# Will this change to a Trainium2 kernel pass its check?

The kernel runs 4 model parts in a row (moonenc, mixerb, ret350, qwenmoe) on the 8 cores of one Trainium2 chip. It is written with Tile and Bass and kept as a source tree under src/, which a build step joins into one file. The check builds it, runs it in the instruction-level simulator with the race detector on, and compares the outputs with a reference. The source before the change passes.

## The change

~~~diff
--- a/src/common/stream.py
+++ b/src/common/stream.py
@@ -7,7 +7,7 @@
     return [(whole, whole[:, w * i : w * i + w], src[:, w * i : w * i + w]) for i in range(n)]
 def columns(whole, src, width):
     return [(whole, whole[:, :, at : at + width], src[:, :, at : at + width]) for at in range(0, whole.shape[2], width)]
-def issue(k, engine, loads, after=None):
+def issue(k, engine, loads, after=None, landed=None):
     at, first = 0, k.streamed
     if after is not None:
         early.take(k, writes=[x for i, (x, _, _) in enumerate(loads) if all(x is not y for y, _, _ in loads[:i])], engine=engine)
@@ -18,7 +18,7 @@
             n += 1
         done = {(k.ring[(first + i) % RING], 16): [loads[at][0]] for i in range(at, n)}
         if after is not None and at == 0:
-            early.take(k, writes=[k.sent[after]], engine=engine)
+            early.take(k, [landed] if landed is not None else (), [k.sent[after]], engine=engine)
         with k.tc.tile_critical(name=f"load{first + at}", done=done):
             for i in range(at, n):
                 engine.dma_start(out=loads[i][1], in_=loads[i][2]).then_inc(k.ring[(first + i) % RING], 16)
--- a/src/mixerb/channels.py
+++ b/src/mixerb/channels.py
@@ -14,7 +14,7 @@
     start(k, t)
     for b in range(NB):
         nc.tensor.matmul(halves(a)[b // 3][:, b % 3], z[:, b * 128 : b * 128 + 128], eye, start=False, stop=False, skip_group_check=True)
-    for n, wait in ((2, (s.dve, 1)), (1, (s.dve, 2)), (1, (s.dve, 3)), (1, (s.dve, 5)), (1, (s.pool, 1))):
+    for n, wait in ((3, (s.dve, 1)), (2, (s.dve, 2)), (2, (s.dve, 3)), (2, (s.dve, 5)), (1, (s.pool, 1))):
         nc.tensor.wait_ge(*wait)
         warm.fill(k, n, 0)
     nc.tensor.wait_ge(s.dve, 6)
@@ -78,20 +78,16 @@
                 lhs, rhs = t["w_c0down"][:, m, b * 128 : b * 128 + 128], t["mhid"][:, m // 6, m % 6]
                 mm = nc.tensor.matmul(outs[j][:, b % 3], lhs, rhs, start=False, stop=m == FB - 1, skip_group_check=True)
         mm.then_inc(s.pe, 1)
-    nc.vector.wait_ge(s.pe, 1)
-    nc.vector.tensor_copy(t["y1T0"], outs[0][:, :, main]).then_inc(s.dve, 1)
-    nc.vector.tensor_copy(t["y1U0"], outs[0][:, :, rest]).then_inc(s.dve, 1)
-    nc.scalar.wait_ge(s.pe, 2)
-    nc.scalar.copy(t["y1T1"], outs[1][:, :, main]).then_inc(s.act, 1)
-    nc.scalar.copy(t["y1U1"], outs[1][:, :, rest]).then_inc(s.act, 1)
     done[s.pe, 2] = [t["mhid"], t["w_c0down"], a.pairs[3][:]]
-    done[s.dve, 1], done[s.dve, 2] = [t["y1T0"]], [t["y1U0"], a.pairs[3][:]]
-    done[s.act, 1], done[s.act, 2] = [t["y1T1"]], [t["y1U1"], a.pairs[3][:]]
+    for j in range(2):
+        nc.scalar.wait_ge(s.pe, j + 1)
+        for i, (n, at) in enumerate((("y1T", main), ("y1U", rest))):
+            nc.scalar.copy(t[f"{n}{j}"], outs[j][:, :, at]).then_inc(s.act, 1)
+            done[s.act, 2 * j + i + 1] = [t[f"{n}{j}"]] + [a.pairs[3][:]] * (i == j == 1)
 def rows(k, s, y, t, done, first):
     nc, a, (pe, act) = k.nc, k.arena, first
     ps = a.bank16(1, 0)[0:OWN, 0 : NB * 128]
-    nc.tensor.wait_ge(y.dve, 2)
-    nc.tensor.wait_ge(y.act, 2)
+    nc.tensor.wait_ge(y.act, 4)
     for n, at in (("y1T", slice(0, MAIN)), ("y1U", slice(MAIN, OWN))):
         for b in range(NB):
             mm = nc.tensor.transpose(ps[at, b * 128 : b * 128 + 128], t[f"{n}{b // 3}"][:, b % 3, :], k.c["ident"])
--- a/src/mixerb/tokens.py
+++ b/src/mixerb/tokens.py
@@ -1,4 +1,4 @@
-from src.common import early
+from src.common import early, warm
 from src.common.types import ACT
 from src.mixerb.config import CH, OWN, TB
 def run(k, s, t):
@@ -16,6 +16,7 @@
             mm.then_inc(s.pe, 1)
             nc.scalar.wait_ge(s.pe, m + 1)
             nc.scalar.activation(t["u"][:, m, :], out, ACT.Gelu_apprx_tanh).then_inc(s.act, 1)
+        warm.fill(k, 2, 3)
         for half in range(2):
             for r in range(4 * half, 4 * half + 4):
                 out = zps[half][:, (r % 4) * CH : (r % 4) * CH + CH]
@@ -24,6 +25,7 @@
                         nc.tensor.wait_ge(s.act, m + 1)
                     mm = nc.tensor.matmul(out, t["w_td0"][:, m, r, :], t["u"][:, m, :], start=r % 4 == 0 and m == 0, stop=m == TB - 1, skip_group_check=True)
             mm.then_inc(s.pe, 1)
+        warm.fill(k, 2, 3).then_inc(s.pe, 1)
         nc.vector.wait_ge(s.pe, 4)
         nc.vector.tensor_copy(t["z"][:, 0 : 4 * CH], zps[0]).then_inc(s.dve, 1)
         nc.scalar.wait_ge(s.pe, 5)
@@ -31,6 +33,7 @@
         done[s.pe, 3] = [t["b_tu0"], t["w_tu0"], t["h_all"], k.c["ident"]]
         done[s.act, 3] = [t["u"], a.pairs[0][:], a.pairs[2][:]]
         done[s.pe, 5] = [t["u"], t["w_td0"], *(p[:] for p in a.pairs[0:3])]
+        done[s.pe, 6] = [k.c["zeros"], a.pairs[3][:]]
         done[s.dve, 1] = [t["z"], a.pairs[1][:]]
         done[s.act, 4] = [t["z"], a.pairs[1][:]]
 
--- a/src/moonenc/run.py
+++ b/src/moonenc/run.py
@@ -25,7 +25,7 @@
 def rest(k, t, w, i, done, fillers):
     early.take(k, [k.c["minus_half"]], [k.c["mv"]])
     out = output.emit(k, k.ticks[0], t, w, done, fillers)
-    ready = normed.emit(k, k.ticks[1], t, out, t["gain"][:, 1, i, :], done, (k.ticks[0].pe, 2), (3, 0, 2, 1), beside=lambda: ffn.start(k, t, i))
+    ready = normed.emit(k, k.ticks[1], t, out, t["gain"][:, 1, i, :], done, (k.ticks[0].pe, 2), (4, 0, 3, 2), beside=lambda: ffn.start(k, t, i))
     return ffn.emit(k, k.ticks[2], t, w, i, done, ready), (k.ticks[2].pe, 4)
 def layer_to_layer(k, t, w, w_next, fillers):
     with ticks.section(k, "encoder") as done:
--- a/src/qwenmoe/attention.py
+++ b/src/qwenmoe/attention.py
@@ -10,6 +10,8 @@
     nc, a = k.nc, k.arena
     ps = [a.bank(i // 2, i % 2)[:, 0 : 128 * (u + 1)] for i, (_, u) in enumerate(UNITS)]
     flips = [a.bank16(*at)[:, 0 : 128 * (u + 1)].rearrange("p (c q) -> p c q", q=128) for at, (_, u) in zip(((2, 0), (2, 1), (0, 0), (0, 1)), UNITS)]
+    project.values(k, j, t, 0)
+    project.keep(k, j, t, 0)
     nc.tensor.wait_ge(j.dve, 25)
     for i, (h, u) in enumerate(UNITS):
         scores(nc, k, t, ps[i], h, u).then_inc(s.pe, 1)
@@ -18,13 +20,11 @@
         total, rstd, bias = t["qsum"][:, i : i + 1], t["qrs"][:, u : u + 1], t["nm"][:, 4 + i : 5 + i]
         nc.gpsimd.wait_ge(s.dve, i + 1)
         nc.gpsimd.tensor_tensor(bias, t["nm"][:, i : i + 1], rstd, op=ALU.mult).then_inc(s.pool, 1)
-        if i == 3:
-            project.keep(k, j, t, 0)
         nc.scalar.wait_ge(s.pool, i + 1)
         nc.scalar.activation(p(t, i), ps[i], ACT.Exp, bias=bias, scale=rstd, accum_out=total).then_inc(s.act, 1)
+    project.values(k, j, t, 1)
     project.keep(k, j, t, 1)
     for u in range(2):
-        project.values(k, j, t, u)
         for i in (2 * u, 2 * u + 1):
             norm(nc, s, t, i)
             flip(nc, k, s, t, flips, i)
--- a/src/qwenmoe/project.py
+++ b/src/qwenmoe/project.py
@@ -57,6 +57,7 @@
     mm.then_inc(s.pe, 1)
 def keep(k, s, t, u):
     k.nc.scalar.wait_ge(s.pe, 4 + u)
+    k.nc.scalar.wait_ge(s.dve, 13)
     k.nc.scalar.activation(t["qv"][:, u, :], k.arena.bank(3, u)[:, 0:COLS], ACT.Copy, scale=t["qrs"][:, u : u + 1]).then_inc(s.act, 1)
 def turn(nc, s, t, ps, out, tables, pe, dve):
     c, sn = tables
--- a/src/ret350/rows.py
+++ b/src/ret350/rows.py
@@ -4,8 +4,8 @@
 def emit(k, s, y, t, y1T, done):
     nc, a = k.nc, k.arena
     sq, ps, each = t["sq"], a.bank(0, 0)[0:1, 0:OWN], NB // 2
-    for j, ready in enumerate((y.dve, y.act)):
-        nc.vector.wait_ge(ready, 1)
+    for j in range(2):
+        nc.vector.wait_ge(y.act, 2 * j + 1)
         nc.vector.tensor_tensor(sq[:, each * j : each * j + each], y1T[j], y1T[j], op=ALU.mult).then_inc(s.dve, 1)
     nc.tensor.wait_ge(s.dve, 2)
     for b in range(RB):
--- a/src/schedule.py
+++ b/src/schedule.py
@@ -58,7 +58,7 @@
         moonenc_load.tables(k, me)
         ret350_load.gaps(k, rt)
         warm.run(k, 11, 3)
-        stream.issue(k, nc.sync, l0[6:], after="qkv0")
+        stream.issue(k, nc.sync, l0[6:], after="qkv0", landed=layers[0]["qkv_all"])
         moonenc_load.biases(k, me)
         columns.load(k, nc.sync, k.rows_of_columns)
         columns.load_own(k, nc.sync, k.rows_of_columns[columns.ROWS - 1 : columns.ROWS], k.ins["mixerb_b_td0"], own)
~~~

## Review

The diff moves values(0) and keep(0) of project ahead of the score loop in src/qwenmoe/attention.py, puts values(1) right before keep(1) behind that loop, and adds a wait on dve 13 in keep. This look asks what the whole attention section orders on each engine: where values, keep, scores and flips stand, and which semaphore counts their waits use.

~~~text
$ cat -n src/qwenmoe/attention.py | sed -n '1,75p'
1	from src.common import transposes
2	from src.common.types import ACT, ALU, AX
3	from src.qwenmoe import project
4	from src.qwenmoe.config import HEADS
5	UNITS = [(h, u) for u in range(2) for h in range(HEADS)]
6	P_READY = (6, 8, 12, 14)
7	FLIPPED = (5, 6, 8, 9)
8	MIXED = ((10, 7), (18, 10))
9	def emit(k, s, j, t, done):
10	    nc, a = k.nc, k.arena
11	    ps = [a.bank(i // 2, i % 2)[:, 0 : 128 * (u + 1)] for i, (_, u) in enumerate(UNITS)]
12	    flips = [a.bank16(*at)[:, 0 : 128 * (u + 1)].rearrange("p (c q) -> p c q", q=128) for at, (_, u) in zip(((2, 0), (2, 1), (0, 0), (0, 1)), UNITS)]
13	    nc.tensor.wait_ge(j.dve, 25)
14	    for i, (h, u) in enumerate(UNITS):
15	        scores(nc, k, t, ps[i], h, u).then_inc(s.pe, 1)
16	        nc.vector.wait_ge(s.pe, i + 1)
17	        nc.vector.tensor_reduce(t["nm"][:, i : i + 1], ps[i], axis=AX.X, op=ALU.max, negate=True).then_inc(s.dve, 1)
18	        total, rstd, bias = t["qsum"][:, i : i + 1], t["qrs"][:, u : u + 1], t["nm"][:, 4 + i : 5 + i]
19	        nc.gpsimd.wait_ge(s.dve, i + 1)
20	        nc.gpsimd.tensor_tensor(bias, t["nm"][:, i : i + 1], rstd, op=ALU.mult).then_inc(s.pool, 1)
21	        if i == 3:
22	            project.keep(k, j, t, 0)
23	        nc.scalar.wait_ge(s.pool, i + 1)
24	        nc.scalar.activation(p(t, i), ps[i], ACT.Exp, bias=bias, scale=rstd, accum_out=total).then_inc(s.act, 1)
25	    project.keep(k, j, t, 1)
26	    for u in range(2):
27	        project.values(k, j, t, u)
28	        for i in (2 * u, 2 * u + 1):
29	            norm(nc, s, t, i)
30	            flip(nc, k, s, t, flips, i)
31	        for i in (2 * u, 2 * u + 1):
32	            copy(nc, s, t, flips, i)
33	        nc.tensor.wait_ge(j.act, 7 + u)
34	        mix(nc, a, s, t, u)
35	        nc.scalar.wait_ge(s.pe, MIXED[u][1])
36	        nc.scalar.copy(t[f"mix{u}"], a.bank(3, u)[:, 0 : HEADS * 128]).then_inc(s.act, 1)
37	    done[s.act, 5] = [t["mix0"]]
38	    done[s.pool, 4] = [t["nm"], t["qrs"]]
39	    done[s.act, 6] = [t["nm"], t["qrs"], t["p"], t["qsum"], t["mix1"], *(x[:] for x in a.pairs)]
40	    done[s.pe, 10] = [*(t[n] for n in ("qq", "qk2", "mask", "p", "p0", "p1", "qv")), k.c["ident"], *(x[:] for x in a.pairs)]
41	    done[s.dve, 18] = [*(t[n] for n in ("nm", "qsum", "p", "p0", "p1")), *(x[:] for x in a.pairs)]
42	def p(t, i):
43	    return t["p"][:, i, 0 : 128 * (i // 2 + 1)]
44	def scores(nc, k, t, ps, h, u):
45	    rows, n = slice(64 * h, 64 * h + 64), 128 * (u + 1)
46	    for half in range(2):
47	        q, key = t["qq"][rows, half, u * 128 : u * 128 + 128], t["qk2"][rows, half, 0:n]
48	        nc.tensor.matmul(ps, q, key, start=half == 0, stop=False, skip_group_check=True)
49	    return nc.tensor.matmul(ps[:, n - 128 : n], k.c["ident"], t["mask"], start=False, stop=True, skip_group_check=True)
50	def norm(nc, s, t, i):
51	    total = t["qsum"][:, i : i + 1]
52	    nc.vector.wait_ge(s.act, i + 1)
53	    nc.vector.reciprocal(total, total).then_inc(s.dve, 1)
54	    nc.vector.wait_ge(s.dve, P_READY[i] - 1)
55	    nc.vector.tensor_scalar(p(t, i), p(t, i), total, None, op0=ALU.mult).then_inc(s.dve, 1)
56	def flip(nc, k, s, t, flips, i):
57	    nc.tensor.wait_ge(s.dve, P_READY[i])
58	    transposes.blocks(nc, flips[i], p(t, i), k.c["ident"], 128).then_inc(s.pe, 1)
59	def copy(nc, s, t, flips, i):
60	    h, u = UNITS[i]
61	    nc.vector.wait_ge(s.pe, FLIPPED[i])
62	    nc.vector.tensor_copy(t["p0"][:, h, u * 128 : u * 128 + 128], flips[i][:, 0, :]).then_inc(s.dve, 1)
63	    if u == 1:
64	        nc.vector.tensor_copy(t["p1"][:, h, :], flips[i][:, 1, :]).then_inc(s.dve, 1)
65	def mix(nc, a, s, t, u):
66	    nc.tensor.wait_ge(s.dve, MIXED[u][0])
67	    for h in range(HEADS):
68	        out, cols = a.bank(3, u)[:, 128 * h : 128 * h + 128], slice(128 * h, 128 * h + 128)
69	        parts = [(t["qv"][:, 0, cols], t["p0"][:, h, u * 128 : u * 128 + 128])] + [(t["qv"][:, 1, cols], t["p1"][:, h, :])] * u
70	        for i, (v, pT) in enumerate(parts):
71	            mm = nc.tensor.matmul(out, v, pT, start=h == 0 and i == 0, stop=i == u, skip_group_check=True)
72	    mm.then_inc(s.pe, 1)
~~~

The section calls project.keep and project.values with the semaphores j of the projection, while scores and flips count on s; bank (3, u) takes mix(u) at line 68. This look asks which increments of j.pe, j.dve and j.act stand around values and keep, and what bank (3, u) holds before them.

~~~text
$ cat -n src/qwenmoe/project.py | sed -n '1,80p'
1	from src.common import columns, split
2	from src.common.types import ACT, ALU
3	from src.qwenmoe.config import COLS, NB, OWN, TOKENS
4	ON_ACT = (2, 5, 8, 11, 13, 15)
5	def emit(k, s, t, done):
6	    nc, a, gain = k.nc, k.arena, columns.of(k, "q_a")
7	    src = t["n_all"].rearrange("p r (b t) -> p b r t", b=NB)
8	    rstd, inverse, rest = (t["qrow_all"][:, w].rearrange("p r f -> p (r f)") for w in range(3))
9	    spread, by_token = a.bank(0, 0)[:, 0:TOKENS], a.bank(0, 1)[:, 0:2]
10	    ready, counts = [], [0, 0]
11	    for b in range(2 * NB):
12	        act = b in ON_ACT
13	        dst, x, g = t["hv"][:, b].rearrange("p (r t) -> p r t", t=OWN), src[:, b % NB], gain[:, b : b + 1]
14	        if act:
15	            nc.scalar.activation(dst, x, ACT.Copy, scale=g).then_inc(s.act, 1)
16	        else:
17	            nc.vector.tensor_scalar(dst, x, g, None, op0=ALU.mult).then_inc(s.dve, 1)
18	        counts[act] += 1
19	        ready.append((s.act if act else s.dve, counts[act]))
20	    for b in range(2 * NB):
21	        if b == NB:
22	            split.spread(k, spread, rstd, rest)
23	            for u in range(2):
24	                at = slice(128 * u, 128 * u + 128)
25	                mm = split.column(k, by_token[:, u : u + 1], rstd[:, at], rest[:, at], u == 0)
26	            mm.then_inc(s.pe, 1)
27	        nc.tensor.wait_ge(*ready[b])
28	        for half in range(2):
29	            lhs = t["wq"][:, b, 128 * half : 128 * half + 128]
30	            nc.tensor.matmul(a.bank(2, half)[:, 0:TOKENS], lhs, t["hv"][:, b, :], start=b == 0, stop=False)
31	    for half in range(2):
32	        mm = nc.tensor.matmul(a.bank(2, half)[:, 0:TOKENS], t["b_qk"][:, 0, half, :], inverse, start=False, stop=True)
33	    mm.then_inc(s.pe, 1)
34	    for half in range(2):
35	        out = a.bank(1, half)[:, 0:TOKENS]
36	        for b in range(NB):
37	            lhs = t["wf_k"][:, b, 128 * half : 128 * half + 128]
38	            nc.tensor.matmul(out.rearrange("p (r t) -> p r t", t=OWN), lhs, src[:, b], start=b == 0, stop=False)
39	        mm = nc.tensor.matmul(out, t["b_qk"][:, 1, half, :], inverse, start=False, stop=True)
40	    mm.then_inc(s.pe, 1)
41	    nc.vector.wait_ge(s.pe, 1)
42	    for n in ("qcos", "qsin"):
43	        nc.vector.tensor_tensor(t[n + "_k"], t[n], spread, op=ALU.mult).then_inc(s.dve, 1)
44	    nc.vector.tensor_copy(t["qrs"], by_token).then_inc(s.dve, 1)
45	    turn(nc, s, t, a.bank(2), t["qq"], (t["qcos_s"], t["qsin_s"]), 2, 13)
46	    turn(nc, s, t, a.bank(1), t["qk2"], (t["qcos_k"], t["qsin_k"]), 3, 19)
47	    done[s.pe, 3] = [t["wf_k"], t["wq"], t["b_qk"]]
48	    done[s.pe, 5] = [*(t[n] for n in ("n_all", "raw_v", "hv", "b_v", "qrow_all")), k.c["ones"], *(p[:] for p in a.pairs)]
49	    done[s.act, 8] = [t["n_all"], t["hv"], k.c["cols"], t["qv"], t["qrs"], a.pairs[3][:]]
50	    names = ("n_all", "qk2", "qq", "qcos", "qsin", "qcos_s", "qsin_s", "qcos_k", "qsin_k", "qrs", "qta", "qtb", "hv")
51	    done[s.dve, 25] = [*(t[n] for n in names), k.c["cols"], *(a.pairs[i][:] for i in (0, 1, 2))]
52	def values(k, s, t, u):
53	    ps, at = k.arena.bank(3, u)[:, 0:COLS], slice(u * 128, u * 128 + 128)
54	    k.nc.tensor.matmul(ps, t["qrow_all"][:, 1].rearrange("p r f -> p (r f)")[:, at], t["b_v"], start=True, stop=False)
55	    for b in range(2 * NB):
56	        mm = k.nc.tensor.matmul(ps, t["hv"][:, b, at], t["raw_v"][:, b, :], start=False, stop=b == 2 * NB - 1)
57	    mm.then_inc(s.pe, 1)
58	def keep(k, s, t, u):
59	    k.nc.scalar.wait_ge(s.pe, 4 + u)
60	    k.nc.scalar.activation(t["qv"][:, u, :], k.arena.bank(3, u)[:, 0:COLS], ACT.Copy, scale=t["qrs"][:, u : u + 1]).then_inc(s.act, 1)
61	def turn(nc, s, t, ps, out, tables, pe, dve):
62	    c, sn = tables
63	    nc.vector.wait_ge(s.pe, pe)
64	    for half, last in ((0, ALU.subtract), (1, ALU.add)):
65	        nc.vector.wait_ge(s.dve, dve + 3 * half)
66	        nc.vector.tensor_tensor(t["qta"], ps[:, half, 0:TOKENS], c, op=ALU.mult).then_inc(s.dve, 1)
67	        nc.vector.tensor_tensor(t["qtb"], ps[:, 1 - half, 0:TOKENS], sn, op=ALU.mult).then_inc(s.dve, 1)
68	        nc.vector.wait_ge(s.dve, dve + 3 * half + 2)
69	        nc.vector.tensor_tensor(out[:, half, :], t["qta"], t["qtb"], op=last).then_inc(s.dve, 1)
~~~

Lines 12 to 46, with turn at lines 61 to 69, give each j.dve increment; lines 26, 33, 40 and 57 give j.pe counts 1, 2, 3 and then values. The value of NB and the caller were not shown. This look asks for NB, where attention.emit is called, and who declares raw_v, b_v, qrs and qv.

~~~text
$ grep -rnE 'attention\.emit|project\.emit|raw_v|b_v"|early\.take|early\.|^NB|^COLS|"qrs"|"qv"|y\.dve|y\.act|landed|def fill|warm\.fill|stream\.issue|RB =|^OWN' src
src/qwenmoe/config.py:4:OWN = 32
src/qwenmoe/config.py:8:COLS = 256
src/qwenmoe/config.py:9:NB = 8
src/qwenmoe/config.py:15:SPLIT |= {"qwenmoe_" + n: (_ALL,) for n in ("b_q", "b_k", "b_v")}
src/qwenmoe/output.py:12:    early.look(k, 0)
src/qwenmoe/output.py:13:    early.touch(k, t["y3_0"], t["y3_1"])
src/qwenmoe/project.py:44:    nc.vector.tensor_copy(t["qrs"], by_token).then_inc(s.dve, 1)
src/qwenmoe/project.py:48:    done[s.pe, 5] = [*(t[n] for n in ("n_all", "raw_v", "hv", "b_v", "qrow_all")), k.c["ones"], *(p[:] for p in a.pairs)]
src/qwenmoe/project.py:49:    done[s.act, 8] = [t["n_all"], t["hv"], k.c["cols"], t["qv"], t["qrs"], a.pairs[3][:]]
src/qwenmoe/project.py:50:    names = ("n_all", "qk2", "qq", "qcos", "qsin", "qcos_s", "qsin_s", "qcos_k", "qsin_k", "qrs", "qta", "qtb", "hv")
src/qwenmoe/project.py:54:    k.nc.tensor.matmul(ps, t["qrow_all"][:, 1].rearrange("p r f -> p (r f)")[:, at], t["b_v"], start=True, stop=False)
src/qwenmoe/project.py:56:        mm = k.nc.tensor.matmul(ps, t["hv"][:, b, at], t["raw_v"][:, b, :], start=False, stop=b == 2 * NB - 1)
src/qwenmoe/project.py:60:    k.nc.scalar.activation(t["qv"][:, u, :], k.arena.bank(3, u)[:, 0:COLS], ACT.Copy, scale=t["qrs"][:, u : u + 1]).then_inc(s.act, 1)
src/qwenmoe/rows.py:12:    warm.fill(k, 5, 2)
src/qwenmoe/rows.py:24:    warm.fill(k, 2, 2)
src/qwenmoe/plan.py:5:    ("b_v", [1, COLS], BF16),
src/qwenmoe/plan.py:19:    ("qrs", [128, 2], F32),
src/qwenmoe/plan.py:25:    ("qv", [128, 2, COLS], BF16),
src/qwenmoe/plan.py:49:    on = [("raw_q", [128, *RAW], BF16), ("raw_v", [128, *RAW], BF16), ("qw_o", [128, *RAW], BF16)]
src/qwenmoe/run.py:14:        project.emit(k, k.ticks[2], t, done)
src/qwenmoe/run.py:15:        attention.emit(k, k.ticks[4], k.ticks[2], t, done)
src/qwenmoe/run.py:27:    early.take(k, [t[n] for n in ("raw_v", "raw_q", "raw", "qw_o", "wf_k", "wq")], [*pairs, k.c["mv"], t["p"]], engine=k.nc.sync)
src/qwenmoe/attention.py:18:        total, rstd, bias = t["qsum"][:, i : i + 1], t["qrs"][:, u : u + 1], t["nm"][:, 4 + i : 5 + i]
src/qwenmoe/attention.py:38:    done[s.pool, 4] = [t["nm"], t["qrs"]]
src/qwenmoe/attention.py:39:    done[s.act, 6] = [t["nm"], t["qrs"], t["p"], t["qsum"], t["mix1"], *(x[:] for x in a.pairs)]
src/qwenmoe/attention.py:40:    done[s.pe, 10] = [*(t[n] for n in ("qq", "qk2", "mask", "p", "p0", "p1", "qv")), k.c["ident"], *(x[:] for x in a.pairs)]
src/qwenmoe/attention.py:69:        parts = [(t["qv"][:, 0, cols], t["p0"][:, h, u * 128 : u * 128 + 128])] + [(t["qv"][:, 1, cols], t["p1"][:, h, :])] * u
src/qwenmoe/load.py:9:    nc.sync.dma_start(out=t["b_v"], in_=ins["qwenmoe_b_v"].rearrange("(o n) -> o n", o=1))
src/mixerb/tokens.py:9:        early.take(k, [t["w_tu0"], t["w_td0"], t["b_tu0"]])
src/mixerb/config.py:4:OWN = 80
src/mixerb/config.py:11:NB = 6
src/mixerb/channels.py:19:        warm.fill(k, n, 0)
src/mixerb/channels.py:44:    warm.fill(k, 6, 0)
src/mixerb/channels.py:93:    nc.tensor.wait_ge(y.dve, 2)
src/mixerb/channels.py:94:    nc.tensor.wait_ge(y.act, 2)
src/mixerb/run.py:8:    early.look(k, 1)
src/mixerb/run.py:9:    early.look(k, 0, 2, 1, act=True)
src/mixerb/run.py:14:    early.take(k, [t[n] for n in ("w_c0up", "w_c0down", "b_c0up", "b_c0down")], [t[n] for n in ("mhid", "y1T0", "y1T1")])
src/schedule.py:49:        stream.issue(k, nc.sync, l0[0:6])
src/schedule.py:61:        stream.issue(k, nc.sync, l0[6:], after="qkv0")
(91 lines in all)
~~~

NB is 8, so ten vector multiplications, two tables and qrs at line 44 make qrs the 13th j.dve increment. The grep pointed to src/qwenmoe/plan.py for qv, qrs and raw_v. This look asks whether qv, which keep(0) may now write before j.dve 25, shares bytes with a tile still being read.

~~~text
$ cat -n src/qwenmoe/plan.py | sed -n '1,75p'
1	from src.common import arena
2	from src.common.types import BF16, F32
3	from src.qwenmoe.config import COLS, HEADS, NB, OWN, ROT, TOKENS
4	SMALL = [
5	    ("b_v", [1, COLS], BF16),
6	    ("b_qk", [1, 2, 2, 128], BF16),
7	    ("mask", [128, 128], BF16),
8	    ("qtrig", [128, 2, 2, ROT], BF16),
9	    ("qcos", [128, TOKENS], BF16),
10	    ("qsin", [128, TOKENS], BF16),
11	    ("qcos_s", [128, TOKENS], F32),
12	    ("qsin_s", [128, TOKENS], F32),
13	]
14	RAW = [2 * NB, COLS]
15	WORK = [
16	    ("qsq", [128, NB, OWN], BF16),
17	    ("qcol", [OWN, 4], F32),
18	    ("qrow", [1, 3, OWN], BF16),
19	    ("qrs", [128, 2], F32),
20	    ("qcos_k", [128, TOKENS], F32),
21	    ("qsin_k", [128, TOKENS], F32),
22	    ("hv", [128, 2 * NB, TOKENS], BF16),
23	    ("qq", [128, 2, TOKENS], BF16),
24	    ("qk2", [128, 2, TOKENS], BF16),
25	    ("qv", [128, 2, COLS], BF16),
26	    ("nm", [128, 8], F32),
27	    ("qsum", [128, 8], F32),
28	    ("p", [128, 4, TOKENS], BF16),
29	    ("p0", [128, HEADS, TOKENS], BF16),
30	    ("p1", [128, HEADS, 128], BF16),
31	    ("mix0", [128, HEADS * 128], BF16),
32	    ("mix1", [128, HEADS * 128], BF16),
33	    ("res", [128, 2, COLS], BF16),
34	    ("y3_0", [128, COLS], BF16),
35	    ("y3_1", [128, COLS], BF16),
36	]
37	LAND = [
38	    ("n_all", [128, 8, NB * OWN], BF16),
39	    ("mix0_all", [128, 8, HEADS * 128], BF16),
40	    ("mix1_all", [128, 8, HEADS * 128], BF16),
41	    ("y3_0_all", [128, 8, COLS], BF16),
42	    ("y3_1_all", [128, 8, COLS], BF16),
43	]
44	def place(a):
45	    t = a.pack(arena.SMALL_QWENMOE, arena.HAND, SMALL)
46	    tail = arena.SLOT_C + 32768
47	    t |= a.pack(tail, arena.SLAB, [("raw", [128, *RAW], BF16), ("wf_k", [128, NB, COLS], BF16)])
48	    t |= a.pack(arena.WORK + 10240, arena.WORK + 12288, [("ftmp", [128, 2, COLS], F32)])
49	    on = [("raw_q", [128, *RAW], BF16), ("raw_v", [128, *RAW], BF16), ("qw_o", [128, *RAW], BF16)]
50	    t |= a.pack(arena.SLOT_B, arena.SLOT_B + 24576, on)
51	    t |= a.pack(arena.SLOT_B + 24576, arena.SLOT_C, [("wq", [128, *RAW], BF16)])
52	    t |= a.pack(arena.LAND - 5120, arena.LAND, [(n, [128, TOKENS], BF16) for n in ("qta", "qtb")])
53	    t |= a.pack(arena.WORK, arena.LAND - 5120, WORK)
54	    t |= a.pack(arena.LAND, arena.TABLES_RET350, LAND)
55	    t |= a.pack(arena.TABLES_RET350, arena.SLOT_A, [("qrow_all", [1, 3, 8, OWN], BF16)])
56	    return t
~~~

Lines 15 to 56 of the plan pack qv in WORK after qk2, with qta and qtb apart, so no overlap among the tiles of the attention appears. The next hazards from the diff are in src/mixerb/channels.py: which counts of s.act and s.dve do earlier waits use, and does bank 3 of warm.fill stay free?

~~~text
$ cat -n src/mixerb/channels.py | sed -n '1,80p'
1	from src.common import columns, norm, transposes, warm
2	from src.common.consts import pick
3	from src.common.types import ACT, ALU
4	from src.mixerb.config import EPS, FB, GROUPS, MAIN, NB, OWN
5	def normed(k, s, t, done):
6	    nc, a = k.nc, k.arena
7	    x2, gains, biases, bias = t["x2"], columns.of(k, "m_c"), columns.of(k, "mb_c"), columns.of(k, "own")[0:OWN]
8	    flips = [a.bank16(0, j)[:, 0 : 3 * OWN].rearrange("p (b t) -> p b t", t=OWN) for j in range(2)]
9	    z, eye = t["z_all"].rearrange("p r c -> p (r c)"), k.c["ident"][0:OWN, 0:OWN]
10	    nc.vector.scalar_tensor_tensor(x2, z, bias, t["xm"], op0=ALU.add, op1=ALU.add).then_inc(s.dve, 1)
11	    nc.vector.wait_ge(s.dve, 1)
12	    norm.moments(k, s, [x2[:, 0:384], x2[:, 384:768]], EPS, 1)
13	    norm.apply(k, s, x2, t["hm2"], 1)
14	    start(k, t)
15	    for b in range(NB):
16	        nc.tensor.matmul(halves(a)[b // 3][:, b % 3], z[:, b * 128 : b * 128 + 128], eye, start=False, stop=False, skip_group_check=True)
17	    for n, wait in ((2, (s.dve, 1)), (1, (s.dve, 2)), (1, (s.dve, 3)), (1, (s.dve, 5)), (1, (s.pool, 1))):
18	        nc.tensor.wait_ge(*wait)
19	        warm.fill(k, n, 0)
20	    nc.tensor.wait_ge(s.dve, 6)
21	    for j in range(2):
22	        transposes.blocks(nc, flips[j], t["hm2"][:, 384 * j : 384 * j + 384], k.c["ident"], 128).then_inc(s.pe, 1)
23	    for b in range(NB):
24	        g, c = gains[:, b : b + 1], biases[:, b : b + 1]
25	        if b < 3:
26	            nc.vector.wait_ge(s.pe, 1)
27	            nc.vector.tensor_scalar(t["hmT"][:, b, :], flips[0][:, b, :], g, c, op0=ALU.mult, op1=ALU.add).then_inc(s.dve, 1)
28	        else:
29	            nc.scalar.wait_ge(s.pe, 2)
30	            nc.scalar.activation(t["hmT"][:, b, :], flips[1][:, b - 3, :], ACT.Identity, bias=c, scale=g).then_inc(s.act, 1)
31	    done[s.dve, 9] = [t["z_all"], t["xm"], x2, k.c["stats"], k.c["mv"], k.c["cols"], t["hm2"], t["hmT"], a.pairs[0][:]]
32	    done[s.act, 3] = [t["hmT"], k.c["cols"], a.pairs[0][:]]
33	    done[s.pool, 1] = [k.c["mv"], k.c["minus_half"]]
34	    done[s.pe, 2] = [*(t[n] for n in ("hm2", "xm", "z_all", "b_c0up", "b_c0down", "b_td")), *(k.c[n] for n in ("ident", "ones", "zeros")), a.pairs[0][:]]
35	def start(k, t):
36	    nc, a = k.nc, k.arena
37	    for g, (lo, hi) in enumerate(GROUPS):
38	        nc.tensor.matmul(hidden(a)[g], t["b_c0up"], pick(k.c, 128, lo, hi, OWN), start=True, stop=False, skip_group_check=True)
39	    for b in range(NB):
40	        out, cols = halves(a)[b // 3][:, b % 3], slice(b * 128, b * 128 + 128)
41	        parts = ((t["xm"][:, cols], k.c["ident"][0:OWN, 0:OWN]), (t["b_c0down"][:, cols], k.c["ones"][0:1, 0:OWN]), (k.c["ones"][0:1, :], t["b_td"]))
42	        for i, (lhs, rhs) in enumerate(parts):
43	            nc.tensor.matmul(out, lhs, rhs, start=b % 3 == 0 and i == 0, stop=False, skip_group_check=True)
44	    warm.fill(k, 6, 0)
45	def hidden(a):
46	    return [a.bank(1 + g // 2, g % 2)[:, 0 : 6 * OWN].rearrange("p (m t) -> p m t", t=OWN) for g in range(4)]
47	def up(k, s, n, t, done):
48	    nc, a = k.nc, k.arena
49	    ready = {b: (n.dve, 7 + b) if b < 3 else (n.act, b - 2) for b in range(NB)}
50	    def product(g, m, b, last):
51	        out, lhs = hidden(a)[g][:, m - GROUPS[g][0]], t["w_c0up"][:, b, m * 128 : m * 128 + 128]
52	        return nc.tensor.matmul(out, lhs, t["hmT"][:, b, :], start=False, stop=last, skip_group_check=True)
53	    for g, (lo, hi) in enumerate(GROUPS):
54	        if g == 0:
55	            for b in (0, 3, 1, 4, 2, 5):
56	                nc.tensor.wait_ge(*ready[b])
57	                for m in range(lo, hi):
58	                    mm = product(g, m, b, b == 5)
59	        else:
60	            for m in range(lo, hi):
61	                for b in range(NB):
62	                    mm = product(g, m, b, b == NB - 1)
63	        mm.then_inc(s.pe, 1)
64	        nc.scalar.wait_ge(s.pe, g + 1)
65	        nc.scalar.activation(t["mhid"][:, g], hidden(a)[g], ACT.Gelu_apprx_tanh).then_inc(s.act, 1)
66	    done[s.pe, 4] = [t["hmT"], t["w_c0up"], a.pairs[1][:], a.pairs[2][:]]
67	    done[s.act, 4] = [t["mhid"], a.pairs[1][:], a.pairs[2][:]]
68	def halves(a):
69	    return [a.bank(3, j)[:, 0 : 3 * OWN].rearrange("p (b t) -> p b t", t=OWN) for j in range(2)]
70	def down(k, s, u, t, done):
71	    nc, a = k.nc, k.arena
72	    outs, main, rest = halves(a), slice(0, MAIN), slice(MAIN, OWN)
73	    for j in range(2):
74	        for m in range(FB):
75	            if j == 0 and m % 6 == 0:
76	                nc.tensor.wait_ge(u.act, m // 6 + 1)
77	            for b in range(3 * j, 3 * j + 3):
78	                lhs, rhs = t["w_c0down"][:, m, b * 128 : b * 128 + 128], t["mhid"][:, m // 6, m % 6]
79	                mm = nc.tensor.matmul(outs[j][:, b % 3], lhs, rhs, start=False, stop=m == FB - 1, skip_group_check=True)
80	        mm.then_inc(s.pe, 1)
~~~

In the neighbouring section of the diff, src/mixerb/tokens.py, warm.fill gets a then_inc on s.pe. This look asks which pairs the section takes, what s.pe counts the waits there use, and what is declared released at each count.

~~~text
$ cat -n src/mixerb/tokens.py | sed -n '1,40p'
1	from src.common import early
2	from src.common.types import ACT
3	from src.mixerb.config import CH, OWN, TB
4	def run(k, s, t):
5	    nc, a = k.nc, k.arena
6	    ups, zps = a.bank(0, 0)[:, 0 : TB * CH], [a.bank(1, half)[0:OWN, 0 : 4 * CH] for half in range(2)]
7	    done = {}
8	    with k.tc.tile_critical(name="mixer_tokens", done=done):
9	        early.take(k, [t["w_tu0"], t["w_td0"], t["b_tu0"]])
10	        for m in range(TB):
11	            out = a.bank(m // 2 * 2, m % 2)[:, 0:CH]
12	            pick = k.c["ident"][0:TB, m : m + 1].to_broadcast([TB, CH])
13	            nc.tensor.matmul(out, t["b_tu0"], pick, start=True, stop=False)
14	            for r in range(8):
15	                mm = nc.tensor.matmul(out, t["w_tu0"][:, r, m * 128 : m * 128 + 128], t["h_all"][:, r, :], start=False, stop=r == 7)
16	            mm.then_inc(s.pe, 1)
17	            nc.scalar.wait_ge(s.pe, m + 1)
18	            nc.scalar.activation(t["u"][:, m, :], out, ACT.Gelu_apprx_tanh).then_inc(s.act, 1)
19	        for half in range(2):
20	            for r in range(4 * half, 4 * half + 4):
21	                out = zps[half][:, (r % 4) * CH : (r % 4) * CH + CH]
22	                for m in range(TB):
23	                    if r == 0:
24	                        nc.tensor.wait_ge(s.act, m + 1)
25	                    mm = nc.tensor.matmul(out, t["w_td0"][:, m, r, :], t["u"][:, m, :], start=r % 4 == 0 and m == 0, stop=m == TB - 1, skip_group_check=True)
26	            mm.then_inc(s.pe, 1)
27	        nc.vector.wait_ge(s.pe, 4)
28	        nc.vector.tensor_copy(t["z"][:, 0 : 4 * CH], zps[0]).then_inc(s.dve, 1)
29	        nc.scalar.wait_ge(s.pe, 5)
30	        nc.scalar.copy(t["z"][:, 4 * CH : 8 * CH], zps[1]).then_inc(s.act, 1)
31	        done[s.pe, 3] = [t["b_tu0"], t["w_tu0"], t["h_all"], k.c["ident"]]
32	        done[s.act, 3] = [t["u"], a.pairs[0][:], a.pairs[2][:]]
33	        done[s.pe, 5] = [t["u"], t["w_td0"], *(p[:] for p in a.pairs[0:3])]
34	        done[s.dve, 1] = [t["z"], a.pairs[1][:]]
35	        done[s.act, 4] = [t["z"], a.pairs[1][:]]
~~~

The down section keeps mhid and pairs[3] on s.pe 2 and pairs[3] on s.act counts; tokens releases pairs 0 to 2 at s.pe 5, and the diff adds pairs[3] and zeros at 6. This look asks what warm.fill returns and writes.

~~~text
$ grep -rnE . src/common/warm.py
1:def run(k, count, pair, half=1):
2:    with k.tc.tile_critical(name="warm", done={(k.warm, 1): [k.c["zeros"], k.arena.pairs[pair][:]]}):
3:        fill(k, count, pair, half).then_inc(k.warm, 1)
4:def fill(k, count, pair, half=1):
5:    moving = k.c["zeros"].unsqueeze(1).to_broadcast([128, 4, 128])
6:    out = k.arena.bank(pair, half).rearrange("p (a b) -> p a b", a=4)
7:    for i in range(count):
8:        mm = k.nc.tensor.matmul(out, k.c["zeros"], moving, start=True, stop=True)
9:    return mm
~~~

warm.fill returns its last matmul at line 9 and writes bank (pair, 1) from zeros, so then_inc on it is valid. Next, y1T0 and y1U0 now come from the scalar engine by the diff. Which lines over src read y1T or y1U, and which ticks do tokens, down and rows receive?

~~~text
$ grep -rnE 'y1T|y1U|down\(k|rows\.emit|rows\(k|channels\.|tokens\.run|ret350_rows|ticks\.section|def (section|take|look|touch)|"qkv_all"|"qkv0"|k\.sent\[' src
src/qwenmoe/run.py:4:    rows.emit(k, k.ticks[1], t, x, done)
src/qwenmoe/run.py:5:def send_rows(k, t, x):
src/qwenmoe/run.py:13:    with ticks.section(k, "qwen_heads") as done:
src/mixerb/plan.py:33:    halves = [(f"{n}{j}", [128, NB // 2, w], BF16) for n, w in (("y1T", MAIN), ("y1U", OWN - MAIN)) for j in range(2)]
src/mixerb/channels.py:70:def down(k, s, u, t, done):
src/mixerb/channels.py:82:    nc.vector.tensor_copy(t["y1T0"], outs[0][:, :, main]).then_inc(s.dve, 1)
src/mixerb/channels.py:83:    nc.vector.tensor_copy(t["y1U0"], outs[0][:, :, rest]).then_inc(s.dve, 1)
src/mixerb/channels.py:85:    nc.scalar.copy(t["y1T1"], outs[1][:, :, main]).then_inc(s.act, 1)
src/mixerb/channels.py:86:    nc.scalar.copy(t["y1U1"], outs[1][:, :, rest]).then_inc(s.act, 1)
src/mixerb/channels.py:88:    done[s.dve, 1], done[s.dve, 2] = [t["y1T0"]], [t["y1U0"], a.pairs[3][:]]
src/mixerb/channels.py:89:    done[s.act, 1], done[s.act, 2] = [t["y1T1"]], [t["y1U1"], a.pairs[3][:]]
src/mixerb/channels.py:90:def rows(k, s, y, t, done, first):
src/mixerb/channels.py:95:    for n, at in (("y1T", slice(0, MAIN)), ("y1U", slice(MAIN, OWN))):
src/mixerb/channels.py:101:    done[s.pe, pe + 1] = [t["y1U0"], t["y1U1"], k.c["ident"], a.pairs[1][:]]
src/mixerb/run.py:5:def send_rows(k, t):
src/mixerb/run.py:10:    tokens.run(k, k.ticks[1], t)
src/mixerb/run.py:13:    channels.normed(k, k.ticks[2], t, done)
src/mixerb/run.py:14:    early.take(k, [t[n] for n in ("w_c0up", "w_c0down", "b_c0up", "b_c0down")], [t[n] for n in ("mhid", "y1T0", "y1T1")])
src/mixerb/run.py:15:    channels.up(k, k.ticks[0], k.ticks[2], t, done)
src/mixerb/run.py:16:def down(k, t, done):
src/mixerb/run.py:17:    channels.down(k, k.ticks[1], k.ticks[0], t, done)
src/mixerb/run.py:19:    channels.rows(k, k.ticks[0], k.ticks[1], t, done, first=(4, 4))
src/schedule.py:36:    landing = [w[n] for w in layers for n in ("qkv_all", "mix_all")] + [mx["h_all"], mx["z_all"], rt["hr0_all"], rt["hr1_all"], rt["po0_all"], rt["po1_all"], rt["ms_all"]]
src/schedule.py:61:        stream.issue(k, nc.sync, l0[6:], after="qkv0")
src/schedule.py:84:        with ticks.section(k, "encoder_mixer") as done:
src/schedule.py:87:            mixerb_rows.emit(k, k.ticks[4], mx, y0, ready, done)
src/schedule.py:89:        mixerb.send_rows(k, mx)
src/schedule.py:90:        ret350_load.pick_rows(k, rt)
src/schedule.py:99:        y1T = [mx["y1T0"], mx["y1T1"]]
src/schedule.py:100:        with ticks.section(k, "mixer_ret") as done:
src/schedule.py:102:            ret350_load.fold_rows(k, k.ticks[3], rt, ("w_k", "w_q", "w_v"), done)
src/schedule.py:103:            mixerb.down(k, mx, done)
src/schedule.py:104:            ret350.rows_out(k, rt, y1T, done)
src/schedule.py:106:        ret350.send_rows(k, rt, y1T)
src/schedule.py:117:        ret350.up(k, rt, y1T)
src/schedule.py:119:        with ticks.section(k, "ret_down") as done:
src/schedule.py:122:            ret350.down(k, rt, done)
src/schedule.py:123:        qwenmoe.send_rows(k, qw, rt["y2N"])
src/schedule.py:124:        with ticks.section(k, "qwen_rows") as done:
src/ret350/rows.py:4:def emit(k, s, y, t, y1T, done):
(78 lines in all)
~~~

y1T0 and y1T1 are also passed to ret350 by schedule.py lines 99 to 117, and the diff lets line 61 wait on qkv_all. This look asks what runs on nc.sync around line 61, and what stands between tokens and down, which share ticks[1].

~~~text
$ cat -n src/schedule.py | sed -n '32,110p'
32	def run(tc, ins, outs):
33	    k = Kernel(tc, ins, outs)
34	    me, layers = moonenc_plan.place(k.arena)
35	    mx, rt, qw = mixerb_plan.place(k.arena), ret350_plan.place(k.arena), qwenmoe_plan.place(k.arena)
36	    landing = [w[n] for w in layers for n in ("qkv_all", "mix_all")] + [mx["h_all"], mx["z_all"], rt["hr0_all"], rt["hr1_all"], rt["po0_all"], rt["po1_all"], rt["ms_all"]]
37	    landing += [qw["n_all"], qw["qrow_all"], qw["mix0_all"], qw["mix1_all"], qw["y3_0_all"], qw["y3_1_all"], k.res, *k.rows]
38	    with tc.manual_schedule(), exchange.enter(tc, landing) as k.cc:
39	        nc, own = k.nc, moonenc_config.SEGMENTS
40	        l0, l1 = (moonenc_load.weights(k, w, i) for i, w in enumerate(layers))
41	        lm = mixerb_load.weights(k, mx)
42	        lr = ret350_load.weights(k, rt)
43	        nc.vector.memset(k.c["first"], 0.0)
44	        k.pid, at_act = nc.sync.partition_id(), nc.scalar.partition_id()
45	        tables.load(k, ACT.Exp)
46	        moonenc_load.tokens(k, (nc.sync, nc.scalar), (k.pid, at_act), me["x16"])
47	        moonenc_load.gains(k, nc.scalar, me)
48	        ret350_load.decay(k, nc.scalar, rt)
49	        stream.issue(k, nc.sync, l0[0:6])
50	        moonenc_load.turns(k, nc.sync, me)
51	        k.half = nc.vector.partition_id() % 2
52	        consts.build(nc, k.c)
53	        ret350_load.iotas(k, rt)
54	        consts.build_late(nc, k.c)
55	        warm.run(k, 6, 3)
56	        moonenc.start(k, me, layers[0])
57	        k.half_pool = nc.gpsimd.partition_id() % 2
58	        moonenc_load.tables(k, me)
59	        ret350_load.gaps(k, rt)
60	        warm.run(k, 11, 3)
61	        stream.issue(k, nc.sync, l0[6:], after="qkv0")
62	        moonenc_load.biases(k, me)
63	        columns.load(k, nc.sync, k.rows_of_columns)
64	        columns.load_own(k, nc.sync, k.rows_of_columns[columns.ROWS - 1 : columns.ROWS], k.ins["mixerb_b_td0"], own)
65	        ret350_load.small(k, rt)
66	        moonenc.heads_out(k, me, layers[0], 0)
67	        warm.run(k, 16, 3)
68	        ret350_load.fade(k, rt, (0, 1, 2))
69	        tables.load(k, ACT.Gelu_apprx_tanh)
70	        early.look(k, 1)
71	        stream.issue(k, nc.sync, l1, after="heads0")
72	        mixerb_load.small(k, mx)
73	        qwenmoe_load.small(k, qw)
74	        moonenc.layer_to_layer(k, me, *layers, fillers=0)
75	        tables.load(k, ACT.Exp)
76	        ret350_load.fade(k, rt, (3,))
77	        warm.run(k, 9, 3)
78	        columns.turn(k, k.rows_of_columns)
79	        stream.issue(k, nc.sync, lm[0:7], after="qkv1")
80	        moonenc.heads_out(k, me, layers[1], 1)
81	        tables.load(k, ACT.Gelu_apprx_tanh)
82	        ret350_load.turns(k, rt)
83	        stream.issue(k, nc.sync, lm[7:12], after="heads1")
84	        with ticks.section(k, "encoder_mixer") as done:
85	            y0, ready = moonenc.rest(k, me, layers[1], 1, done, fillers=6)
86	            warm.fill(k, 8, 3)
87	            mixerb_rows.emit(k, k.ticks[4], mx, y0, ready, done)
88	            early.take(k, [layers[1][n] for n in ("w_o", "w_up", "w_down")] + [mx["g_t0"], mx["b_t0"]], [mx["hm"]])
89	        mixerb.send_rows(k, mx)
90	        ret350_load.pick_rows(k, rt)
91	        mixerb.prepare(k, mx)
92	        stream.issue(k, nc.sync, lm[12:13], after="rows")
93	        warm.run(k, 20, 3)
94	        mixerb.channels_out(k, mx)
95	        y0 = exchange.rows_to_rank0(k, "y0", 0, mx["xm"][:, 0:416], k.outs[0], own)
96	        exchange.to_rank0(k, [y0])
97	        stream.issue(k, nc.sync, lm[13:] + lr["w_k"] + lr["w_q"] + lr["w_v"] + lr["w_g"] + lr["w_o"], after="chans")
98	        qwenmoe_load.tables(k, qw)
99	        y1T = [mx["y1T0"], mx["y1T1"]]
100	        with ticks.section(k, "mixer_ret") as done:
101	            mixerb.up(k, mx, done)
102	            ret350_load.fold_rows(k, k.ticks[3], rt, ("w_k", "w_q", "w_v"), done)
103	            mixerb.down(k, mx, done)
104	            ret350.rows_out(k, rt, y1T, done)
105	            mixerb.flip(k, mx, done)
106	        ret350.send_rows(k, rt, y1T)
107	        y1 = exchange.rows_to_rank0(k, "y1", 1, mx["y1"], k.outs[1], own)
108	        exchange.to_rank0(k, [y1])
109	        ret350_head.pick_norms(k, rt)
110	        ret350.fold_late(k, rt)
~~~

schedule.py lines 100 to 105 keep down, ret350.rows_out and flip in one section, and tokens outside it; line 61 issues after qkv0. What writes qkv_all was not shown. This look asks how early.take makes an engine wait for reads and writes, which decides landed and the new writer of y1T0.

~~~text
$ grep -rnE . src/common/early.py
1:def take(k, reads=(), writes=(), engine=None):
2:    engine = engine or k.nc.gpsimd
3:    if reads:
4:        engine.keepalive_nop([engine.lower_ap(x) for x in reads])
5:    if writes:
6:        engine.clobber_nop([engine.lower_ap(x) for x in writes])
7:def look(k, *pairs, act=False):
8:    for i in pairs:
9:        (k.nc.scalar.copy if act else k.nc.vector.tensor_copy)(k.c["seen"][0:1, act : act + 1], k.arena.bank(i, 0)[0:1, 0:1])
10:def touch(k, *tensors, act=False):
11:    for x in tensors:
12:        row = slice(x.start_partition(), x.start_partition() + 1)
13:        first = (slice(0, 1),) * len(x.shape)
14:        if act:
15:            last = k.nc.scalar.copy(x[first], k.c["zeros"][row, 0:1] if len(x.shape) == 2 else k.c["zeros"][row, 0:1].unsqueeze(2))
16:        else:
17:            last = k.nc.vector.memset(x[first], 0.0)
18:    return last
~~~

Lines 4 to 6 of early.py place a read or overwrite nop on the given engine, so landed would hold nc.sync until qkv_all is written. The new s.pe 6 in tokens has no wait inside that section. This look asks where the ticks semaphores are allocated or cleared.

~~~text
$ grep -rnE 'ticks|sem_clear|\.clear\(|alloc_semaphore|qkv_all|k\.sent|sent =' src/common
src/common/stream.py:4:    return [tc.alloc_semaphore(f"ring{i}") for i in range(RING)]
src/common/stream.py:21:            early.take(k, writes=[k.sent[after]], engine=engine)
src/common/exchange.py:12:    k.sent[lane] = src
src/common/exchange.py:17:    k.sent[lane] = src
src/common/ticks.py:6:    return [Ticks(*(tc.alloc_semaphore(f"{e}{i}") for e in Ticks._fields)) for i in range(SETS)]
~~~

src/common allocates ticks once and shows no clear there. exchange.py lines 12 and 17 set k.sent to the source. This look asks how a sent tile reaches its landing and what orders landed on nc.sync.

~~~text
$ cat -n src/common/exchange.py | sed -n '1,60p'
1	from concourse import mybir
2	from concourse.replica_groups import get_cc_xor_peer_info
3	from src.common.types import BF16, CORES, GROUPS
4	LANES = ["qkv0", "heads0", "qkv1", "heads1", "rows", "chans", "hr0", "hr1", "ms", "po0", "po1", "n", "nr", "mix0", "mix1", "y0", "y1", "y2", "res", "y3_0", "y3_1"]
5	def ring_of_rows(nc):
6	    return [nc.dram_tensor(f"rows{i}", [8, 64 * 1024], BF16)[:, :] for i in range(3)]
7	def enter(tc, landing):
8	    return tc.collective(replica_groups=GROUPS, shared_outs=landing, sems=len(LANES))
9	def gather(k, lane, out, src, pattern, sizes=None):
10	    sem = k.cc.sems[LANES.index(lane)]
11	    inc = k.cc.remote_dma_broadcast_einops(out, src, remote_sem=sem, repeat=pattern, sizes=sizes)
12	    k.sent[lane] = src
13	    k.cc.wait_inc(sem, inc, acquire=[out])
14	def scatter(k, lane, out, src, pattern, sizes=None):
15	    sem = k.cc.sems[LANES.index(lane)]
16	    inc = k.cc.remote_dma_broadcast_einops(out, src, remote_sem=sem, rearrange=pattern, sizes=sizes)
17	    k.sent[lane] = src
18	    k.cc.wait_inc(sem, inc, acquire=[out])
19	def route(arm, r):
20	    peer = get_cc_xor_peer_info(arm.logical, (arm.logical ^ r) % CORES, node_id_4=arm.node_id_4)
21	    return {"pid": peer.peer_pid, "routing_id": peer.peer_routing_id, "dma_engine_mask": peer.peer_dma_mask}
22	def to_rank0(k, sends):
23	    landed = sum(16 if r < 4 else 8 for r in range(CORES))
24	    for arm in k.tc.SwitchCoreId([mybir.EngineType.Pool]):
25	        r = arm.logical % CORES
26	        way = route(arm, 0)
27	        assert bin(way["dma_engine_mask"]).count("1") == (16 if r < 4 else 8), (r, way)
28	        for lane, buf, src, _ in sends:
29	            k.cc.remote_dma(buf(r), src, remote_sem=k.cc.sems[LANES.index(lane)], **way)
30	        for lane, buf, _, _ in sends if r == 0 else ():
31	            k.cc.wait_inc(k.cc.sems[LANES.index(lane)], landed, acquire=[buf(None)])
32	def store(k, sends):
33	    for arm in k.tc.SwitchCoreId([mybir.EngineType.SP]):
34	        for _, _, _, stores in sends if arm.logical % CORES == 0 else ():
35	            for out, part in stores:
36	                k.nc.sync.dma_start(out=out, in_=part)
37	def rows_to_rank0(k, lane, slot, rows, out, segments):
38	    n, width = rows.shape
39	    buf, stores = k.rows[slot][:, 0 : n * width].rearrange("r (p f) -> r p f", p=n), []
40	    for at, n, first in segments:
41	        dst = out[first : first + 8 * n, :].rearrange("(r t) f -> r t f", t=n)
42	        stores.append((dst, buf[:, at : at + n, :]))
43	    return lane, lambda r: k.rows[slot] if r is None else buf[r], rows, stores
~~~

By exchange.py lines 9 to 18, gather and scatter both send remotely and acquire the landing through wait_inc, so landed makes nc.sync wait for data sent before line 61 of schedule.py, if moonenc.start holds that send, as is likely. Open hazards remain: clearing ticks after s.pe 6, the rest of src/ret350/rows.py, and moonenc fills. Does the changed kernel pass the check?

## Verdict

1. The change moves values and keep in the attention, moves the y1T0 and y1U0 copies to the scalar engine, adds warm fills and makes the loads issued at schedule.py line 61 wait for qkv_all.
2. qrs: keep(0) formerly followed s.pool 3, which follows the projection on vector. Now it waits for j.dve 13: ten multiplications (project.py 11-19, NB 8), two tables (42-43) and qrs (44). Closed.
3. Bank (3, u) and qv: values writes bank (3, u) in j.pe order 4, 5; keep waits for 4 + u; mix waits for j.act 7 + u before rewriting it. project.py 9, 30 and 35 use pairs 0 to 2, and plan.py packs qv apart from its neighbours in WORK. Closed within the section.
4. Engine order: values holds no wait_ge, so the tensor engine reaches the j.dve 25 wait and the scores; keep(1) needs values(1), queued ahead of every flip. No cycle there.
5. y1T and y1U: scalar counts run 1, 2, 3, 4; ret350 waits for 1 and 3, rows for 4, matching the tiles. Other lines of ret350 rows were not read.
6. Tokens: fill returns a matmul and writes bank (3, 1); channels.py 43 restarts that bank with start=True, and pairs[3] is released at s.pe 6. The clearing of that count was not seen; open, likely handled through done.
7. landed: nc.sync waits for a transfer whose landing was likely acquired earlier; likely no cycle. moonenc fills were not read.
The heaviest risk, the early keep, is guarded, so the kernel likely passes.

Forecast: passes.

## The check

~~~text
tile_stack_moonenc_mixerb_ret350_qwenmoe.py: 49 modules, 1985 lines
Relative error of output 0 in the simulator: 4.362e-03
Relative error of output 1 in the simulator: 5.190e-03
Relative error of output 2 in the simulator: 7.404e-03
Relative error of output 3 in the simulator: 8.104e-03
1 passed
~~~

## What the pass rests on

The changed kernel passed, with four output errors of 4.362e-03 to 8.104e-03. Which guard carries the early keep is the question: line 44 of project.py writes qrs on vector, and keep reads it on scalar. This patch removes the new dve 13 wait to see whether the race detector reports that pair.

The wait on j.dve 13 in keep guards the scalar read of qrs against the vector write of qrs at line 44 of project.py, the 13th vector increment. Before the change keep(0) followed a scalar wait on s.pool 3, which came after that write. Now keep(0) stands ahead of those waits, and its other wait, j.pe 4, carries vector order up to dve 10 through the waits on ready at line 27. Without the dve wait nothing orders the write before the read, so the race detector should report qrs, although the data likely arrives in time.

~~~diff
--- a/src/qwenmoe/project.py
+++ b/src/qwenmoe/project.py
@@ -57,7 +57,6 @@
     mm.then_inc(s.pe, 1)
 def keep(k, s, t, u):
     k.nc.scalar.wait_ge(s.pe, 4 + u)
-    k.nc.scalar.wait_ge(s.dve, 13)
     k.nc.scalar.activation(t["qv"][:, u, :], k.arena.bank(3, u)[:, 0:COLS], ACT.Copy, scale=t["qrs"][:, u : u + 1]).then_inc(s.act, 1)
 def turn(nc, s, t, ps, out, tables, pe, dve):
     c, sn = tables
~~~

Data race: the build should succeed and the simulator's race detector should raise RaceCondition between the vector write of qrs at line 44 of src/qwenmoe/project.py and the scalar activation in keep that reads qrs as its scale.

~~~text
tile_stack_moonenc_mixerb_ret350_qwenmoe.py: 49 modules, 1984 lines
E   concourse.bass_interp.WorkerRaceCondition: Worker process crashed during simulation: 1 (exit code 1), 2 (exit code 1), 3 (exit code 1), 4 (exit code 1), 5 (exit code 1), 6 (exit code 1), 7 (exit code 1), 8 (exit code 1)
E   Worker 1 raised bass_rust.RaceCondition: Single-core race (core 0)
E   READ(timed_kernel/qrs_254) without proper synchronization with prior op WRITE(timed_kernel/qrs_254) which is DVE instruction #241, but this READ is only synchronized with DVE instructions through #238.
E   Prior Instruction I-5177 : DVE TensorCopy out=[dt.float32@timed_kernel/qrs_254_set:[[2, 128], [1, 2]]] in=[dt.float32@pair0_set+512:[[1024, 128], [1, 2]]]  update:S[dve2]++1 layer=timed_kernel
E   Current Instruction I-5218 : ACT Activation wait:S[DVE_88]>=50 out=[dt.bfloat16@timed_kernel/qv_260_set:[[512, 128], [1, 256]]] in=[dt.float32@pair3_set:[[1024, 128], [1, 256]], 0, dt.float32@timed_kernel/qrs_254_set:[[2, 128], [1, 1]], 0] func=ActivationFunctionType.Copy  update:S[act2]++1 layer=timed_kernel
E   Prior WRITE AP: PhysicalAccessPattern(ap=[[2, 128], [1, 2]], offset=0, dtype=dt.float32, dynamic_ap_info=None, memref='timed_kernel/qrs_254', memsetref='timed_kernel/qrs_254_set', shape_register=None, bass_ap=None)
E   Current READ AP: PhysicalAccessPattern(ap=[[2, 128], [1, 1]], offset=0, dtype=dt.float32, dynamic_ap_info=None, memref='timed_kernel/qrs_254', memsetref='timed_kernel/qrs_254_set', shape_register=None, bass_ap=None)
E   Shadow view of prior WRITE:1916
E   Shadow view of current READ:1956
E   Prior Instruction Traceback:
E     File "test_sim_stack_moonenc_mixerb_ret350_qwenmoe.py", line 1161, in test_tile_stack_moonenc_mixerb_ret350_qwenmoe
E       _rtest()
E     File "test_sim_stack_moonenc_mixerb_ret350_qwenmoe.py", line 867, in test_tile_stack_moonenc_mixerb_ret350_qwenmoe
E       _ret = tile_stack_moonenc_mixerb_ret350_qwenmoe_kernel(tc, ins, outs)
E     File "src/main.py:8, in tile_stack_moonenc_mixerb_ret350_qwenmoe_kernel
E       schedule__run(tc, ins, outs)
E     File "src/schedule.py:137, in schedule__run
E       qwenmoe_run__attend(k, qw)
E     File "src/qwenmoe/run.py:14, in qwenmoe_run__attend
E       qwenmoe_project__emit(k, k.ticks[2], t, done)
E     File "src/qwenmoe/project.py:44, in qwenmoe_project__emit
E       nc.vector.tensor_copy(t["qrs"], by_token).then_inc(s.dve, 1)
E   Current Instruction Traceback:
E     File "test_sim_stack_moonenc_mixerb_ret350_qwenmoe.py", line 1161, in test_tile_stack_moonenc_mixerb_ret350_qwenmoe
E       _rtest()
E     File "test_sim_stack_moonenc_mixerb_ret350_qwenmoe.py", line 867, in test_tile_stack_moonenc_mixerb_ret350_qwenmoe
E       _ret = tile_stack_moonenc_mixerb_ret350_qwenmoe_kernel(tc, ins, outs)
E     File "src/main.py:8, in tile_stack_moonenc_mixerb_ret350_qwenmoe_kernel
E       schedule__run(tc, ins, outs)
E     File "src/schedule.py:137, in schedule__run
E       qwenmoe_run__attend(k, qw)
E     File "src/qwenmoe/run.py:15, in qwenmoe_run__attend
E       qwenmoe_attention__emit(k, k.ticks[4], k.ticks[2], t, done)
E     File "src/qwenmoe/attention.py:14, in qwenmoe_attention__emit
E       qwenmoe_project__keep(k, j, t, 0)
E     File "src/qwenmoe/project.py:60, in qwenmoe_project__keep
E       k.nc.scalar.activation(t["qv"][:, u, :], k.arena.bank(3, u)[:, 0:qwenmoe_config__COLS], common_types__ACT.Copy, scale=t["qrs"][:, u : u + 1]).then_inc(s.act, 1)
E   caused by RuntimeError: in instruction I-5218: OpDebugInfo(OpDebugInfoData { op_name: None, tensorizer_id: None, filename: Some("tile_stack_moonenc_mixerb_ret350_qwenmoe.py"), lineno: Some(1168), bass_funcname: Some("qwenmoe_project__keep"), kernel_name: Some("test_tile_stack_moonenc_mixerb_ret350_qwenmoe:timed_kernel"), 
E   (The other workers' errors are in this exception's `raised`, and on stderr.)
1 failed
~~~

## Why

In src/qwenmoe/attention.py the change moves keep(0) ahead of the scalar waits on s.pool. Before it, keep(0) stood behind the wait for s.pool 3, whose gpsimd increment followed vector work queued after the qrs write at line 44 of src/qwenmoe/project.py. In the changed kernel, keep's wait for j.dve 13, the count of that write, orders the pair. That kernel passed; with this wait alone removed, the simulator raised RaceCondition on qrs: the write was DVE instruction #241, the read in keep(0) was synchronized only through #238. The runs do not isolate the other hunks.

In these versions keep(0)'s scalar read of qrs held behind a scalar wait that reached the vector write or later vector work, and failed where keep's own wait, j.pe 4, carried vector order short of it.

Read before the verdict: src/qwenmoe/attention.py:1-75, src/qwenmoe/project.py:1-80, src/qwenmoe/plan.py:1-75, src/mixerb/channels.py:1-80, src/mixerb/tokens.py:1-40, src/schedule.py:32-110, src/common/exchange.py:1-60.
